# Will this change to a Trainium2 kernel pass its check?

The kernel runs 3 model parts in a row (gemma, jetmoe, whisper) on the 8 cores of one Trainium2 chip. It is written with Tile and Bass and kept as a source tree under src/, which a build step joins into one file. The check builds it, runs it in the instruction-level simulator with the race detector on, and compares the outputs with a reference. The source before the change passes.

## The change

~~~diff
--- a/src/common/plan.py
+++ b/src/common/plan.py
@@ -115,8 +115,8 @@
         "shared_rows": (6, 7),
         "gathered": (1, 2, 3, 4, 5, 7),
         "cut": ({"vector": 0, "scalar": 1}, {"vector": 2, "scalar": 3}, {"vector": 4}, {"scalar": 5}),
-        "turned": ((6, 7), (6, 7), (0, 1), (4, 5)),
-        "sums": ({"vector": 2, "scalar": 3}, {"vector": 6, "scalar": 7}, {"vector": 0}, {"scalar": 1}),
+        "turned": ((6, 7), (6, 7), (6, 7), (6, 7)),
+        "sums": ({"vector": 0, "scalar": 1}, {"vector": 2, "scalar": 3}, {"vector": 0}, {"scalar": 1}),
     },
     "whisper": {
         "ln_rows": 5,
--- a/src/gemma/down.py
+++ b/src/gemma/down.py
@@ -3,7 +3,7 @@
 from src.common.matmul import accumulate, scaled_sum
 from src.common.norms import square_sum
 from src.common.types import ALU, P, SP
-from src.gemma.config import COLS, NG, NT, ROOT_D
+from src.gemma.config import COLS, D, NG, ROOT_D
 from src.gemma.oproj import scale
 ORDER = [(r, g, j) for some in (range(6), (6, 7)) for g in range(NG) for r in some for j in range(3)]
 def down(k, t):
@@ -19,7 +19,10 @@
     own = k.x1[:, t, :]
     scaled_sum(k.nc, own, k.y2[t % 2][:], scale(k, t, "z"), own)
     k.ex_out.everyone(k.out_all[t][:], own, **slots(1)).wait()
-def store(k):
-    tiles = [(k.out[P * t : P * t + P, :], k.out_all[t][:].rearrange("p r c -> p (r c)")) for t in range(NT)]
-    store_on_root(k, {SP: tiles})
+def store(k, tiles):
+    moves = []
+    for t in tiles:
+        rows, out = k.out_all[t][:].rearrange("p r c -> p (r c)"), k.out[P * t : P * t + P, :]
+        moves += [(out[:, c : c + 768], rows[:, c : c + 768]) for c in range(0, D, 768)]
+    store_on_root(k, {SP: moves})
 
--- a/src/jetmoe/combine.py
+++ b/src/jetmoe/combine.py
@@ -48,10 +48,10 @@
 def copy_sums(k, g):
     for cols, ob, name in sum_places(k, g):
         copy(k.nc, DVE if name == "vector" else ACT, k.near[in_batch(g)[0]][0:OWN, 0, cols], ob)
-def sum_batch(k, i, arrival):
+def sum_batch(k, i):
     for g in BATCHES[i]:
         start_sums(k, g)
-    arrival.wait()
+    k.arrivals[i].wait()
     for g in BATCHES[i]:
         finish_sums(k, g)
         copy_sums(k, g)
--- a/src/jetmoe/config.py
+++ b/src/jetmoe/config.py
@@ -34,6 +34,7 @@
 DOWN_BANKS = ((0, 3), (3, 3), (6, 2), (8, 2), (10, 3), (13, 3))
 CUT_BANKS, TURN_BANKS, SUM_BANKS = (BANKS["jetmoe"][name] for name in ("cut", "turned", "sums"))
 BATCHES = ((0,), (1,), (2, 3))
+LAST = 2
 IN_SBUF = (2, 4, 8)
 DOWN = (
     [(r, 2, 0, 16) for r in range(0, 10, 2)]
--- a/src/jetmoe/down.py
+++ b/src/jetmoe/down.py
@@ -3,8 +3,8 @@
 from src.common.steps import critical, step
 from src.common.types import ACT, BF16, DVE, N_CORES, P, ts
 from src.jetmoe.config import (
-    BATCHES, COMPLETE, CUT_BANKS, DOWN, DOWN_BANKS, GROUPS, NF, N_BANKS, N_GROUPS, N_PIECES, PER_BANK, SEND_BEHIND, SUMS,
-    TB, TURN_BANKS, WIN, in_batch,
+    COMPLETE, CUT_BANKS, DOWN, DOWN_BANKS, GROUPS, LAST, NF, N_BANKS, N_GROUPS, N_PIECES, PER_BANK, SEND_BEHIND, SUMS, TB,
+    TURN_BANKS, WIN, in_batch,
 )
 from src.jetmoe.routed import slots_matmul
 from src.jetmoe.shared import shared_down_products, take_shared_rows
@@ -69,13 +69,18 @@
     src, dst = k.bank[TURN_BANKS[g][u]][:].bitcast(BF16)[:, 0:width], k.y_send[i][:, u, at : at + width]
     step(getattr(k.nc, name), [(p.turned[g], u + 1)], lambda: copy(k.nc, (DVE, ACT)[u], dst, src), p.rows[g])
 def rows_done(k, p):
-    done = {(p.rows[groups[-1]], 2): [k.y_send[i]] for i, groups in enumerate(BATCHES)}
     slots = k.ring.holding(2 * N_PIECES, 2 * N_PIECES + len(DOWN))
-    done[p.rows[N_GROUPS - 1], 2] += [k.yw, k.const.ident, k.hid, *k.bank, *slots]
-    done[p.sent, TB] = [k.s_send, k.hs_all, k.wsd]
-    return done
+    b = k.bank
+    return {
+        (p.sent, TB): [k.s_send, k.hs_all, k.wsd],
+        (p.rows[0], 2): [k.y_send[0], b[0], b[1]],
+        (p.rows[1], 2): [k.y_send[1], b[2], b[3], b[6], b[7], k.const.ident],
+        (p.full[3], 1): [k.hid, *slots],
+        (p.cut[2], 1): [b[4], k.yw],
+        (p.cut[3], 1): [b[5], k.yw],
+    }
 SHARED_BEHIND = {n: n - 1 for n in range(1, TB + 1)}
-TURN_BEHIND = {COMPLETE[0] + 2: (0,), COMPLETE[1] + 1: (1,), COMPLETE[2]: (2, 3)}
+TURN_BEHIND = {COMPLETE[0] + 2: 0, COMPLETE[1] + 1: 1}
 def down_section(k, p):
     with critical(k, "down", rows_done(k, p)):
         for n in range(len(DOWN)):
@@ -83,14 +88,22 @@
             if n in SHARED_BEHIND:
                 see_hidden(k, p, N_BANKS)
                 shared_down_products(k, p, SHARED_BEHIND[n])
-            for g in TURN_BEHIND.get(n, ()):
-                turn_windows(k, p, g)
+            if n in TURN_BEHIND:
+                turn_windows(k, p, TURN_BEHIND[n])
         take_shared_rows(k, p)
         for name in ("vector", "scalar"):
-            for some in ((0,), (1,), (2, 3)):
-                for g in some:
-                    cut_windows(k, p, g, name)
-                for g in some:
+            for g in range(N_GROUPS):
+                cut_windows(k, p, g, name)
+                if g in TURN_BEHIND.values():
                     copy_rows(k, p, g, name)
         k.nc.gpsimd.wait_ge(p.freed, SEND_BEHIND)
+def last_rows_section(k, p):
+    some = [g for g in range(N_GROUPS) if g not in TURN_BEHIND.values()]
+    tiles = [k.y_send[LAST], k.yw, k.const.ident, *(k.bank[b] for b in {b for g in some for b in TURN_BANKS[g]})]
+    with critical(k, "last_rows", {(p.rows[N_GROUPS - 1], 2): tiles}):
+        for g in some:
+            turn_windows(k, p, g)
+        for name in ("vector", "scalar"):
+            for g in some:
+                copy_rows(k, p, g, name)
 
--- a/src/jetmoe/order.py
+++ b/src/jetmoe/order.py
@@ -3,12 +3,12 @@
 from src.jetmoe.combine import (
     collect, owned_mask, owned_positions, owned_products, send_rows, sum_batch, weigh_rows, weigh_turn,
 )
-from src.jetmoe.config import BATCHES, BLOCKS_BEFORE, ND, RING, TB
+from src.jetmoe.config import BLOCKS_BEFORE, LAST, ND, RING, TB
 from src.jetmoe.dispatch import (
     evacuate_gathered, evacuate_tile, gather_tile, norm_scale, slot_scales, slot_scales_prepare, sum_squares,
     transpose_tile,
 )
-from src.jetmoe.down import down_section
+from src.jetmoe.down import down_section, last_rows_section
 from src.jetmoe.loads import keep_own_rows, load_own_gates, load_shared
 from src.jetmoe.overflow import dense, load_flag, overflow_counts, overflow_flag, overflow_limits, overflow_product
 from src.jetmoe.plan import open_exchange, place_early, place_experts, place_routed, place_send, place_start
@@ -93,13 +93,17 @@
     place_send(k)
 def rows(k):
     down_section(k, k.p)
-    k.map.free(*(f"slot{i}" for i in range(RING)), "routed", "sg", "hs_all")
+    k.map.free(*(f"slot{i}" for i in range(RING)), "sg", "hs_all")
     shared_rows_exchange(k)
-    k.arrivals = [send_rows(k, i) for i in range(len(BATCHES))]
-def finish_batch(k, i, hand_on):
-    sum_batch(k, i, k.arrivals[i])
-    hand_on(k, i)
-    collect(k, i)
+    k.arrivals = [send_rows(k, i) for i in range(LAST)]
+def last_rows(k):
+    last_rows_section(k, k.p)
+    k.map.free("routed")
+    k.arrivals.append(send_rows(k, LAST))
+    for i in range(LAST):
+        collect(k, i)
+    sum_batch(k, LAST)
+    collect(k, LAST)
 def end(k):
     k.ex.settle()
     k.map.free("rows", "early", "send", "arrive")
--- a/src/schedule.py
+++ b/src/schedule.py
@@ -5,18 +5,18 @@
 from src.gemma.down import output_columns, store as store_gemma
 from src.gemma.plan import place_output
 from src.gemma.order_mlp import down_tile, end as end_gemma, first_units, last_share, other_units
-from src.jetmoe.combine import store
-from src.jetmoe.config import BATCHES, D as D_JETMOE, EARLY, OWN, RING, TB, batch_columns
+from src.jetmoe.combine import store, sum_batch
+from src.jetmoe.config import D as D_JETMOE, EARLY, LAST, OWN, RING, TB, batch_columns
 from src.jetmoe.loads import load_gates, load_ring, weight_pieces
 from src.jetmoe.order import (
-    begin_start, end, fall_back, finish_batch, first_part, fourth_part, gather, last_tiles, load_counts, projections, rows,
+    begin_start, end, fall_back, first_part, fourth_part, gather, last_rows, last_tiles, load_counts, projections, rows,
     second_part, shared_tile, third_part, turn_half,
 )
 from src.jetmoe.plan import add_slots, place_gates, place_last_bank, place_ring
 from src.whisper.config import D as D_WHISPER
 from src.whisper.loads import load_first
 from src.whisper.order import (
-    before_x, cross_half, first_norm, first_residual, mlp_half as whisper_mlp, queries, self_attention,
+    background, before_x, cross_half, first_norm, first_residual, mlp_half as whisper_mlp, queries, self_attention,
 )
 from src.whisper.plan import open_exchange, place_first, place_late, place_middle, place_small, place_x
 def early_pieces(j, end):
@@ -64,10 +64,11 @@
     load_counts(j)
     end_gemma(g)
 def jetmoe(g, j, w):
+    store_gemma(g, range(NT - 1))
     look_back(g.nc, [g.out_all[NT - 1]])
     add_slots(j, RING)
     load_ring(j, EARLY, RING)
-    store_gemma(g)
+    store_gemma(g, [NT - 1])
     last_tiles(j)
     g.map.free("rows")
     j.map.free("hidden")
@@ -85,11 +86,14 @@
     rows(j)
     place_first(w)
     load_first(w)
-    place_middle(w)
     w.warm = Warm(w, j.warm.zeros)
     before_x(w)
-    for i in range(len(BATCHES)):
-        finish_batch(j, i, hand_on)
+    for i in range(LAST):
+        sum_batch(j, i)
+        hand_on(j, i)
+    last_rows(j)
+    place_middle(w)
+    background(w)
     end(j)
 def whisper(j, w):
     open_exchange(w)
--- a/src/whisper/order.py
+++ b/src/whisper/order.py
@@ -22,11 +22,12 @@
     k.nc.scalar.preload_act_table_set("natural_log_exp_and_others")
     constants(k)
     core_registers(k)
+    feature_columns(k, k.rowsA, k.lnA, k.map.bank("ln_rows", [P, NK, 2]))()
+    qkv_bias(k)
+def background(k):
     k.bg = Background(k, kv_units(k), reads)
     k.late = late_loads(k)
     k.middle = middle_loads(k)
-    feature_columns(k, k.rowsA, k.lnA, k.map.bank("ln_rows", [P, NK, 2]))()
-    qkv_bias(k)
 def first_norm(k):
     load_second(k, ln1_normalize(k))
     k.warm(5, 4)
~~~

## Review

The change splits the JetMoE down section of src/jetmoe/down.py in two and moves bank numbers in src/common/plan.py. What do the current lines of src/jetmoe/down.py wait for and increment?

~~~text
$ cat -n src/jetmoe/down.py | sed -n '1,80p'
1	import concourse.bass as bass
2	from src.common.matmul import copy
3	from src.common.steps import critical, step
4	from src.common.types import ACT, BF16, DVE, N_CORES, P, ts
5	from src.jetmoe.config import (
6	    BATCHES, COMPLETE, CUT_BANKS, DOWN, DOWN_BANKS, GROUPS, NF, N_BANKS, N_GROUPS, N_PIECES, PER_BANK, SEND_BEHIND, SUMS,
7	    TB, TURN_BANKS, WIN, in_batch,
8	)
9	from src.jetmoe.routed import slots_matmul
10	from src.jetmoe.shared import shared_down_products, take_shared_rows
11	def down_place(blk):
12	    return next((b, blk - first) for b, (first, n) in enumerate(DOWN_BANKS) if first <= blk < first + n)
13	def down_matmul(k, w, fb, blk):
14	    b, slot = down_place(blk)
15	    return slots_matmul(
16	        k, SUMS.one(k.bank[b:], slot), w, k.hid[:, fb, :],
17	        first=fb == 0, start=fb == 0 and slot == 0, stop=fb == NF - 1,
18	    )
19	def down_order(n):
20	    _, rows, col, cols = DOWN[n]
21	    groups = [GROUPS[g] for g in range(N_GROUPS) if COMPLETE[g] == n]
22	    spans = [range(first - col, first - col + count) for first, count in groups] or [range(cols)]
23	    return [(a, c) for span in spans for a in range(rows) for c in span]
24	def see_hidden(k, p, banks):
25	    if banks > p.seen:
26	        k.nc.tensor.wait_ge(p.upped, banks)
27	        p.seen = banks
28	def down_pieces(k, p, pieces):
29	    for n in pieces:
30	        row, _, col, cols = DOWN[n]
31	        piece = k.ring.take(k.nc.tensor, 2 * N_PIECES + n)
32	        order = down_order(n)
33	        ends = {sum(GROUPS[g]) - 1: p.full[g] for g in range(N_GROUPS) if COMPLETE[g] == n}
34	        for a, c in order:
35	            fb, blk = row + a, col + c
36	            need = max(down_place(blk)[0], fb // PER_BANK) + 1
37	            see_hidden(k, p, need)
38	            mm = down_matmul(k, piece[:, ts(a * cols + c, P)], fb, blk)
39	            sems = [ends[blk]] if fb == NF - 1 and blk in ends else []
40	            p.signal(mm, *(sems + [p.freed] * ((a, c) == order[-1])))
41	def cut_windows(k, p, g, name):
42	    if name not in CUT_BANKS[g]:
43	        return
44	    nc, b = k.nc, CUT_BANKS[g][name]
45	    at, n = DOWN_BANKS[b]
46	    getattr(nc, name).wait_ge(p.full[g], 1)
47	    sums = SUMS.of_bank(k.bank[b], n)
48	    for c in range(N_CORES):
49	        src = sums[:, :, bass.ds(k.start_of[c], WIN)].rearrange("p a (u r) -> p a u r", u=2)
50	        dst = k.yw[:, at : at + n, :, c, :]
51	        last = nc.vector.tensor_copy(dst, src) if name == "vector" else nc.scalar.copy(dst, src)
52	    last.then_inc(p.cut[g], 1)
53	def turn_windows(k, p, g):
54	    nc, ident = k.nc, k.const.ident
55	    first, n = GROUPS[g]
56	    nc.tensor.wait_ge(p.cut[g], len(CUT_BANKS[g]))
57	    if g == 0:
58	        nc.tensor.wait_ge(p.sent, TB)
59	    elif TURN_BANKS[g] == TURN_BANKS[g - 1]:
60	        nc.tensor.wait_ge(p.rows[g - 1], 2)
61	    for u, b in enumerate(TURN_BANKS[g]):
62	        tb = k.bank[b][:].bitcast(BF16)
63	        for a in range(n):
64	            mm = nc.tensor.transpose(tb[:, ts(a, P)], k.yw[:, first + a, u].rearrange("p s r -> p (s r)"), ident[:])
65	            p.signal(mm, *[p.turned[g]] * (a == n - 1))
66	def copy_rows(k, p, g, name):
67	    u, width = ("vector", "scalar").index(name), GROUPS[g][1] * P
68	    i, at = in_batch(g)
69	    src, dst = k.bank[TURN_BANKS[g][u]][:].bitcast(BF16)[:, 0:width], k.y_send[i][:, u, at : at + width]
70	    step(getattr(k.nc, name), [(p.turned[g], u + 1)], lambda: copy(k.nc, (DVE, ACT)[u], dst, src), p.rows[g])
71	def rows_done(k, p):
72	    done = {(p.rows[groups[-1]], 2): [k.y_send[i]] for i, groups in enumerate(BATCHES)}
73	    slots = k.ring.holding(2 * N_PIECES, 2 * N_PIECES + len(DOWN))
74	    done[p.rows[N_GROUPS - 1], 2] += [k.yw, k.const.ident, k.hid, *k.bank, *slots]
75	    done[p.sent, TB] = [k.s_send, k.hs_all, k.wsd]
76	    return done
77	SHARED_BEHIND = {n: n - 1 for n in range(1, TB + 1)}
78	TURN_BEHIND = {COMPLETE[0] + 2: (0,), COMPLETE[1] + 1: (1,), COMPLETE[2]: (2, 3)}
79	def down_section(k, p):
80	    with critical(k, "down", rows_done(k, p)):
~~~

Lines 41 to 70 show cut_windows reading banks and turn_windows waiting for p.cut, p.sent and p.rows. How does critical hand the tiles and the release semaphores to Tile?

~~~text
$ cat -n src/common/steps.py | sed -n '1,80p'
1	from src.common.types import ALU, as_ap
2	def critical(k, name, done):
3	    return k.tc.tile_critical(name=name, done={key: [as_ap(tile) for tile in tiles] for key, tiles in done.items()})
4	def step(engine, waits, issue, raises=None):
5	    for sem, value in waits:
6	        engine.wait_ge(sem, value)
7	    done = issue()
8	    return done if raises is None else done.then_inc(raises, 1)
9	def gated(nc, func, out, gate, up, scale, scratch, sems=None):
10	    scaled, active, other = scratch
11	    pe, dve, act = sems or (None, None, None)
12	    def behind(*waits):
13	        return waits if sems else ()
14	    def multiply(waits, dst, a, b):
15	        step(nc.vector, waits, lambda: nc.vector.tensor_tensor(out=dst, in0=a, in1=b, op=ALU.mult), dve)
16	    multiply(behind((pe, 1)), scaled, gate, scale)
17	    step(nc.scalar, behind((dve, 1)), lambda: nc.scalar.activation(out=active, in_=scaled, func=func), act)
18	    multiply(behind((pe, 2)), other, up, scale)
19	    multiply(behind((act, 1), (dve, 2)), out, active, other)
~~~

steps.py line 3 shows critical passing each (semaphore, value) with its tiles as done to tile_critical. What bank tables, batches and piece order does src/jetmoe/config.py hold?

~~~text
$ cat -n src/jetmoe/config.py | sed -n '1,80p'
1	from src.common.matmul import Accumulators
2	from src.common.plan import BANKS
3	from src.common.types import EIGHT, N_CORES, P
4	T = 512
5	TB = T // P
6	D = 2048
7	ND = D // P
8	E = 8
9	F = 2816
10	NF = F // P
11	FS = 1408
12	FSL = FS // N_CORES
13	FSA, FSB = P, FSL - P
14	FSJ = FSL // 16
15	DSL = D // N_CORES
16	OWN = T // N_CORES
17	QOWN = OWN // TB
18	EPS = 1e-5
19	CAP = 168
20	WIN = 32
21	STRIDE = 170
22	PER_BANK = 3
23	SUMS = Accumulators(PER_BANK, CAP, STRIDE)
24	N_BANKS = 8
25	UNIT = 2048
26	PIECE = 2 * UNIT
27	N_PIECES = ND * F // PIECE
28	BLOCKS_PER_PIECE = PIECE // P
29	RING = 11
30	EARLY = 5
31	BLOCKS_BEFORE = 11
32	GROUPS = ((0, 6), (6, 4), (10, 3), (13, 3))
33	N_GROUPS = len(GROUPS)
34	DOWN_BANKS = ((0, 3), (3, 3), (6, 2), (8, 2), (10, 3), (13, 3))
35	CUT_BANKS, TURN_BANKS, SUM_BANKS = (BANKS["jetmoe"][name] for name in ("cut", "turned", "sums"))
36	BATCHES = ((0,), (1,), (2, 3))
37	IN_SBUF = (2, 4, 8)
38	DOWN = (
39	    [(r, 2, 0, 16) for r in range(0, 10, 2)]
40	    + [(r, 4, 0, 6) for r in range(10, 22, 4)]
41	    + [(r, 6, 6, 4) for r in range(10, 22, 6)]
42	    + [(r, 4, 10, 6) for r in range(10, 22, 4)]
43	)
44	COMPLETE = (7, 9, 12, 12)
45	SEND_BEHIND = 2 * N_PIECES + COMPLETE[1]
46	def input_shard_spec():
47	    return {
48	        "w_gate": (EIGHT, None, None),
49	        "w_up": (EIGHT, None, None),
50	        "w_down": (EIGHT, None, None),
51	        "w_sg": (None, EIGHT),
52	        "w_su": (None, EIGHT),
53	        "w_sd": (None, EIGHT),
54	    }
55	def batch_columns(i):
56	    first, (last, n) = GROUPS[BATCHES[i][0]][0], GROUPS[BATCHES[i][-1]]
57	    return slice(first * P, (last + n) * P)
58	def batch_width(i):
59	    return batch_columns(i).stop - batch_columns(i).start
60	def in_batch(g):
61	    i = next(i for i, groups in enumerate(BATCHES) if g in groups)
62	    return i, GROUPS[g][0] * P - batch_columns(i).start
~~~

The bank numbers come from a BANKS table that the change edits. What do the first lines of src/common/plan.py name for the three kernels?

~~~text
$ cat -n src/common/plan.py | sed -n '1,80p'
1	SBUF_BYTES = 212_832
2	BANK_BYTES = 2048
3	N_BANKS = 8
4	def _stack(base, sizes):
5	    spans = {}
6	    for name, size in sizes.items():
7	        spans[name] = (base, size)
8	        base += size
9	    return spans
10	def _end(spans, name):
11	    return sum(spans[name])
12	_GEMMA = _stack(
13	    0,
14	    {
15	        "hid0": 18432,
16	        "hid1": 18432,
17	        "hid2": 18432,
18	        "hid3": 18432,
19	        "wo": 9216,
20	        "h2": 18432,
21	        "wr": 9216,
22	        "w0": 24576,
23	        "w1": 24576,
24	        "w2": 24576,
25	        "work": 22400,
26	        "keep": 4288,
27	        "gates": 256,
28	    },
29	)
30	_ALL = {"const": (_end(_GEMMA, "gates"), 1568)}
31	_GEMMA["w1_down"] = (_GEMMA["w1"][0], 8064)
32	_GEMMA["rows"] = (_GEMMA["w2"][0], 18432)
33	_GEMMA["mine"] = (_end(_GEMMA, "rows"), 4736)
34	def _slots(*places):
35	    spans = [(_GEMMA[name][0] + offset + 8192 * i, 8192) for name, offset, count in places for i in range(count)]
36	    return {f"slot{i}": span for i, span in enumerate(spans)}
37	_JETMOE = {
38	    **_slots(("w1", 8064, 2), ("wr", 0, 1), ("hid0", 0, 2), ("hid1", 0, 2), ("hid2", 0, 2), ("hid3", 0, 2)),
39	    "shared": (_GEMMA["work"][0], 16896),
40	    "early": (_GEMMA["work"][0] + 16896, 5504),
41	    "gates": _GEMMA["gates"],
42	    "route": (_GEMMA["h2"][0], 4512),
43	    "hidden": (_GEMMA["h2"][0], 3200),
44	    "zeros": (_GEMMA["wr"][0] + 8192, 1024),
45	    "hs_all": (_GEMMA["hid3"][0] + 16384, 11264),
46	    "arrive": (_GEMMA["h2"][0], 8192),
47	    "near": (_GEMMA["h2"][0] + 8192, 10240),
48	    "xT": (_GEMMA["w0"][0], 16384),
49	    "routed": (_GEMMA["w0"][0], 16384),
50	    "rows": (_GEMMA["w0"][0] + 16384, 16256),
51	    "sg": (_GEMMA["rows"][0], 14784),
52	    "temp": (_GEMMA["mine"][0], 3584),
53	    "keep": _GEMMA["keep"],
54	    "send": (_GEMMA["work"][0], 8192),
55	    "dense_a": (_GEMMA["hid3"][0] + 16384, 11264),
56	    "dense_b": (_GEMMA["rows"][0], 11264),
57	    "dense_w": (_GEMMA["h2"][0], 18432),
58	}
59	def _on(name, offset, size):
60	    return (_JETMOE[name][0] + offset, size)
61	_WHISPER = {
62	    "x": (_end(_JETMOE, "temp"), 2560),
63	    "load1": _on("sg", 0, 18432),
64	    "load2": _on("hs_all", 0, 11264),
65	    "load3": _on("shared", 8192, 8704),
66	    "keep": _on("keep", 0, 4288),
67	    "temp": _on("temp", 0, 3584),
68	    "w_mid": _on("slot5", 0, 18432),
69	    "w_up": _on("slot7", 0, 18432),
70	    "w_down": _on("slot3", 0, 18432),
71	    "memT": _on("slot9", 0, 16384),
72	    "kv": _on("routed", 0, 16384),
73	    "land": _on("slot0", 0, 16384),
74	    "small": _on("slot2", 0, 8192),
75	    "residual": _on("early", 0, 5504),
76	    "late1": _on("rows", 0, 12288),
77	    "residual2": _on("rows", 12288, 3968),
78	    "late2": _on("arrive", 0, 8192),
79	}
80	PLAN = {"all": _ALL, "gemma": _GEMMA, "jetmoe": _JETMOE, "whisper": _WHISPER}
~~~

The bank table of src/common/plan.py is in its later lines. Which banks does each step name there?

~~~text
$ cat -n src/common/plan.py | sed -n '81,150p'
81	BANKS = {
82	    "gemma": {
83	        "xT": (0, 1, 6),
84	        "k": 2,
85	        "v": 3,
86	        "q": (4, 5),
87	        "rot": 7,
88	        "scores": 6,
89	        "pT": 1,
90	        "mix": 7,
91	        "g_a2": 0,
92	        "g_m2": 2,
93	        "y": (2, 3),
94	        "row_y": 1,
95	        "row_x": 7,
96	        "row_z": 0,
97	        "sum_y": 0,
98	        "sum_x": 6,
99	        "sum_z": 0,
100	        "x1T": 0,
101	        "r2": 6,
102	        "w_gate": (4, 2),
103	        "w_up": (5, 3),
104	        "w_gate_section": (0, 2, 4),
105	        "w_up_section": (1, 3, 5),
106	        "y2": (6, 7),
107	    },
108	    "jetmoe": {
109	        "route": 5,
110	        "weigh": 4,
111	        "all": tuple(range(N_BANKS)),
112	        "x_turned": 6,
113	        "shared": 0,
114	        "shared_turned": 6,
115	        "shared_rows": (6, 7),
116	        "gathered": (1, 2, 3, 4, 5, 7),
117	        "cut": ({"vector": 0, "scalar": 1}, {"vector": 2, "scalar": 3}, {"vector": 4}, {"scalar": 5}),
118	        "turned": ((6, 7), (6, 7), (0, 1), (4, 5)),
119	        "sums": ({"vector": 2, "scalar": 3}, {"vector": 6, "scalar": 7}, {"vector": 0}, {"scalar": 1}),
120	    },
121	    "whisper": {
122	        "ln_rows": 5,
123	        "b_qkv": 4,
124	        "hT": (7, 5),
125	        "x_own": 3,
126	        "qk": 6,
127	        "v": 7,
128	        "qkT": 5,
129	        "qkcT": 7,
130	        "self_scores": (6, 5, 7),
131	        "self_pT": 6,
132	        "self_mix": 5,
133	        "memT": (0, 1),
134	        "kv": (2, 3, 4),
135	        "kv_last": (6, 7),
136	        "columns": (5, 6),
137	        "gram": 7,
138	        "cq_rows": 0,
139	        "cq_gb": 5,
140	        "cq": 7,
141	        "cqT": 7,
142	        "cqcT": 5,
143	        "cross_scores": (0, 3),
144	        "cross_pT": (0, 1, 3, 4),
145	        "norm": 0,
146	        "cross_mix": (2, 5),
147	        "upgb": 4,
148	        "x2T": 7,
149	        "up": (0, 1, 2, 3, 4),
150	        "spread3": 6,
~~~

Which SBUF regions does src/jetmoe/plan.py place for routed, send, rows, arrive and early?

~~~text
$ cat -n src/jetmoe/plan.py | sed -n '1,80p'
1	from src.common.arena import Space
2	from src.common.ring import Ring
3	from src.common.types import F32, I32, N_CORES, P
4	from src.jetmoe.config import (
5	    BATCHES, CAP, D, DSL, E, FSJ, FSL, IN_SBUF, ND, NF, N_BANKS, OWN, PIECE, RING, T, TB, batch_width,
6	)
7	def place_gates(k):
8	    k.gates = k.map.tile("gates", "gates", [P, TB, E])
9	    k.gT16 = k.map.tile("gates", "gT16", [P, ND])
10	def place_early(k):
11	    m: Space = k.map
12	    k.ws = m.tile("shared", "ws", [P, 2, ND, FSL])
13	    k.wsd = m.tile("shared", "wsd", [P, FSJ, DSL])
14	    k.gates_own = m.tile("early", "gates_own", [OWN, E])
15	    k.lower = m.tile("early", "lower", [P, P])
16	    k.iota1 = m.tile("early", "iota1", [P, CAP], F32)
17	    k.before = m.tile("early", "before", [P, E + 1])
18	    k.pair = m.tile("early", "pair", [P, OWN])
19	    k.is_mine = m.tile("early", "is_mine", [P, E], F32)
20	    k.total = m.tile("early", "total", [P, E])
21	    k.gT = m.tile("early", "gT", [P, ND], F32)
22	    k.pos1 = m.tile("early", "pos1", [P, TB, E], F32)
23	    k.pick = m.tile("early", "pick", [P, TB, CAP])
24	    k.starts = m.tile("early", "starts", [1, E + 1], I32)
25	    k.weigh = m.tile("early", "weigh", [P, 2, OWN])
26	    k.groups = m.tile("early", "groups", [P, N_CORES + 1])
27	    k.limit = m.tile("early", "limit", [N_CORES + 1, 1], F32)
28	    k.flag = m.tile("early", "flag", [1, 1], I32)
29	    k.ssq = m.tile("early", "ssq", [P, TB], F32)
30	    k.rstd = m.tile("early", "rstd", [P, TB], F32)
31	def place_ring(k):
32	    k.ring = Ring(k.sems, RING)
33	def add_slots(k, end):
34	    for n in range(len(k.ring.slots), end):
35	        k.ring.slots.append(k.map.tile(f"slot{n}", f"slot{n}", [P, PIECE]))
36	def place_start(k):
37	    m = k.map
38	    k.xT = m.tile("xT", "xT", [P, ND, T])
39	    k.sx = m.tile("rows", "sx", [P, D])
40	    k.hT = m.tile("rows", "hT", [P, ND, CAP])
41	    k.hsT = m.tile("rows", "hsT", [P, 2, T])
42	    k.s_send = m.tile("rows", "s_send", [P, TB, DSL])
43	    k.slot_rstd = m.tile("rows", "slot_rstd", [P, CAP], F32)
44	    k.hs_last = m.tile("rows", "hs_last", [P, FSL])
45	    k.sg_last = m.tile("rows", "sg_last", [P, FSL], F32)
46	    k.bank = [None, *(m.bank("all", [P, 512], turn=i) for i in range(1, N_BANKS))]
47	def place_last_bank(k):
48	    k.bank[0] = k.map.bank("all", [P, 512])
49	def place_experts(k):
50	    m = k.map
51	    k.hs_all = m.tile("hs_all", "hs_all", [P, FSJ, T])
52	    k.y_recv = [m.tile("arrive", f"y_recv{i}", [P, 2, batch_width(i)]) for i in range(len(BATCHES))]
53	    k.near, k.far = [], []
54	    for i, in_sbuf in enumerate(IN_SBUF):
55	        n, rows = batch_width(i), T - in_sbuf * OWN
56	        k.near.append(m.tile("near", f"near{i}", [P, in_sbuf // 2, n]))
57	        k.far.append([k.nc.dram_tensor(f"far{i}", [rows, n], k.near[i].dtype)] if rows else [])
58	    k.sg = m.tile("sg", "sg", [P, NF, CAP], F32)
59	def place_routed(k):
60	    k.map.free("xT")
61	    k.hid = k.map.tile("routed", "hid", [P, NF, CAP])
62	    k.yw = k.map.tile("routed", "yw", [P, ND, 2, N_CORES, 16])
63	def place_send(k):
64	    k.map.free("shared")
65	    k.y_send = [k.map.tile("send", f"y_send{i}", [P, 2, batch_width(i)]) for i in range(len(BATCHES))]
66	def open_exchange(k, *hand_over):
67	    landing = [k.hs_all, k.sx[0:OWN, :], *k.y_recv, *k.near, *(far for fars in k.far for far in fars), *hand_over]
68	    k.ex = k.net.open(landing, sends=3 + 2 * len(BATCHES) + len(hand_over) * 2, lanes=7)
~~~

Which regions do place_first, place_middle and place_late of src/whisper/plan.py take, and do they include the bytes of routed?

~~~text
$ cat -n src/whisper/plan.py | sed -n '1,80p'
1	from src.common.arena import Space
2	from src.common.types import F32, N_CORES, P
3	from src.whisper.config import CW, D, HF, NF, NK, NM, T, TC, UP
4	def place_x(k):
5	    k.x_landing = k.map.tile("x", "x", [P, D])
6	    k.x = k.x_landing[0:T, :]
7	def place_first(k):
8	    m: Space = k.map
9	    k.w_qkv = [m.tile("load1", "w_" + n, [P, NK, CW]) for n in "qkv"]
10	    k.w_ck = [m.tile("load1", f"w_ck{n}", [P, 5, 320]) for n in range(2)]
11	    k.b_qkv = m.tile("load1", "b_qkv", [1, 3, CW])
12	    k.b_ck = m.tile("load1", "b_ck", [1, 320])
13	    k.rowsO = m.tile("load1", "rowsO", [3, CW])
14	    k.b_cq = m.tile("load1", "b_cq", [1, CW])
15	    k.mem = [m.tile("load2", f"mem{f}", [P, D]) for f in range(4)]
16	    k.b_cv = m.tile("load2", "b_cv", [1, 320])
17	    k.w_oO = m.tile("load3", "w_oO", [P, N_CORES, CW])
18	    k.w_oC = m.tile("load3", "w_oC", [P, 2, CW])
19	    k.rowsA = m.tile("load3", "rowsA", [2, D])
20	    k.rowsB = m.tile("load3", "rowsB", [4, D])
21	    k.b_qkvb = m.tile("keep", "b_qkvb", [T, 3, CW])
22	    k.lnA = m.tile("keep", "lnA", [P, NK, 2], F32)
23	    k.lnB = m.tile("keep", "lnB", [P, NK, 4])
24	    k.mask = m.tile("keep", "mask", [T, T])
25	    k.second = m.tile("keep", "second", [1, 2])
26	    k.eps = m.tile("keep", "eps", [P, 1], F32)
27	    k.QA, k.QB, k.QC = (m.tile("keep", n, [P, 120]) for n in ("QA", "QB", "QC"))
28	    k.every16 = m.tile("keep", "every16", [P, 16])
29	    k.b_ckf = m.tile("keep", "b_ckf", [P, 3], F32)
30	    k.b_cvb = m.tile("keep", "b_cvb", [P, 320])
31	    k.own = m.tile("keep", "own", [80, 2, 7], F32)
32	    k.xb = m.tile("keep", "xb", [80, 2, T], F32)
33	    k.upGB = m.tile("keep", "upGB", [P, NM, 2], F32)
34	    k.xn = m.tile("temp", "xn", [T, D])
35	    k.qk = m.tile("temp", "qk", [T, 2, CW])
36	    k.v = m.tile("temp", "v", [T, CW])
37	def place_middle(k):
38	    m = k.map
39	    k.mem += [m.tile("w_mid", f"mem{f}", [P, D]) for f in (4, 5)]
40	    k.w_cq = m.tile("w_mid", "w_cq", [P, NK, CW])
41	    k.w_cv = [m.tile("w_mid", f"w_cv{n}", [P, 5, 320]) for n in range(2)]
42	    k.w_coO = m.tile("w_mid", "w_coO", [P, N_CORES, CW])
43	    k.w_up = m.tile("w_up", "w_up", [P, NK, UP])
44	    k.w_coC = m.tile("w_up", "w_coC", [64, 4, CW])
45	    k.b_up = m.tile("w_up", "b_up", [1, UP])
46	    k.w_down = m.tile("w_down", "w_down", [P, NM, D])
47	    k.P = [m.tile(region, f"P{j}", [120, 2 * HF]) for j, region in enumerate(("w_up", "w_down"))]
48	    k.memT = m.tile("memT", "memT", [P, NK, HF])
49	    k.kn = m.tile("kv", "kn", [P, 2 * HF])
50	    k.vn = m.tile("kv", "vn", [P, NF, 320])
51	    k.kco = m.tile("kv", "kco", [P, HF])
52	def place_small(k):
53	    m = k.map
54	    k.hT = m.tile("small", "hT", [P, NK, T])
55	    k.sP = m.tile("small", "sP", [T, 3, T])
56	    k.qkT = m.tile("small", "qkT", [P, 2, T])
57	    k.qkcT = m.tile("small", "qkcT", [64, 2, T])
58	    k.sPT = [m.tile("small", f"sPT{n}", [T, 2 - n, T]) for n in range(2)]
59	    k.mixO = m.tile("small", "mixO", [P, T])
60	    k.mixC = m.tile("small", "mixC", [32, T])
61	    k.s_mx, k.s_nm, k.s_sum, k.s_rl = (m.tile("small", "s_" + n, [T, 3], F32) for n in ("mx", "nm", "sum", "rl"))
62	    k.sel = m.tile("small", "sel", [120, 2, P])
63	    k.tok = m.tile("small", "tok", [120, 2, T])
64	    k.tokC = m.tile("small", "tokC", [120, TC])
65	def place_late(k):
66	    m = k.map
67	    k.PT = m.tile("late1", "PT", [P, 12, 240])
68	    k.cq_rows = m.tile("late1", "cq_rows", [2, 2, CW])
69	    k.row_of = m.tile("late1", "row_of", [2, 2, T])
70	    k.cq_gb = m.tile("late1", "cq_gb", [T, 2, CW], F32)
71	    k.cq = m.tile("late1", "cq", [T, CW])
72	    k.c_mx, k.c_nm, k.c_rl = (m.tile("late1", n, [120, 2], F32) for n in ("c_mx", "c_nm", "c_rl"))
73	    k.c_sum = m.tile("late1", "c_sum", [120, 3], F32)
74	    k.c_R = m.tile("late1", "c_R", [120, 2, T])
75	    k.c_RC = m.tile("late1", "c_RC", [120, TC])
76	    k.norm = m.tile("late1", "norm", [P, T + TC], F32)
77	    k.cmixO = m.tile("late1", "cmixO", [P, T])
78	    k.cmixC = m.tile("late1", "cmixC", [64, TC])
79	    k.res3 = m.tile("late1", "res3", [T, CW], F32)
80	    k.spread3 = m.tile("late2", "spread3", [P, 2, T], F32)
~~~

The whisper plan puts the kv region over routed, and both routed tiles are placed there until last_rows frees them. The two sections signal, among others, through p.full, p.cut, p.turned and p.rows. How does src/jetmoe/routed.py allot them?

~~~text
$ cat -n src/jetmoe/routed.py | sed -n '1,75p'
1	from src.common.ring import Blocks, Signals
2	from src.common.steps import critical, step
3	from src.common.types import AF, ALU, P
4	from src.jetmoe.config import (
5	    BLOCKS_BEFORE, BLOCKS_PER_PIECE, ND, NF, N_BANKS, N_GROUPS, N_PIECES, PER_BANK, SUMS, TB,
6	)
7	from src.jetmoe.dispatch import evacuate_gathered
8	from src.jetmoe.shared import shared_activate, shared_turn
9	class Pipeline:
10	    def __init__(self, k):
11	        for name in ("started", "tile3", "blocks", "gated", "upped", "filled", "summed", "sent"):
12	            setattr(self, name, k.sems.one(name))
13	        for name in ("full", "cut", "turned", "rows"):
14	            setattr(self, name, k.sems.many(name, N_GROUPS))
15	        self.freed = k.ring.freed
16	        self.seen = 0
17	        self.signal = Signals()
18	def slots_matmul(k, out, lhsT, rhs, first, **how):
19	    if first:
20	        return k.nc.tensor.matmul(out, lhsT, rhs, skip_group_check=True, **how)
21	    reg = k.shape_reg
22	    return k.nc.tensor.matmul(
23	        out.shape_from_register(reg), lhsT, rhs.shape_from_register(reg), skip_group_check=True, **how
24	    )
25	class Projection:
26	    def __init__(self, k, p, phase):
27	        self.k, self.p, self.phase = k, p, phase
28	        self.blocks = Blocks(k.ring, k.nc.tensor, phase * N_PIECES, N_PIECES, BLOCKS_PER_PIECE)
29	    def run(self, order, before=()):
30	        k, p, phase = self.k, self.p, self.phase
31	        before = dict(before)
32	        for j, f in order:
33	            w = self.blocks.at(j * NF + f, P)
34	            before.pop((j, f), lambda: None)()
35	            b, slot = divmod(f, PER_BANK)
36	            mm = slots_matmul(
37	                k, SUMS.one(k.bank, f), w, k.hT[:, j, :],
38	                first=j == 0, start=j == 0 and slot == 0, stop=j == ND - 1,
39	            )
40	            sems = [p.started] if (phase, j, f) == (1, 0, 0) else []
41	            if j == ND - 1 and (slot == PER_BANK - 1 or f == NF - 1):
42	                sems.append(p.filled)
43	            p.signal(mm, *sems, *self.blocks.used(j * NF + f))
44	        assert not before
45	FIRST_ROWS = ((1, 2, 3), (4, 5, 0), (6, 7))
46	def gate_projection(k, p):
47	    wait = k.nc.tensor.wait_ge
48	    groups = [[f for b in banks for f in range(PER_BANK * b, min(PER_BANK * b + PER_BANK, NF))] for banks in FIRST_ROWS]
49	    order = [(j, f) for group in groups for j in range(2) for f in group]
50	    order += [(j, f) for j in range(2, ND) for f in range(NF)]
51	    def finish_shared():
52	        shared_turn(k, TB - 1, k.hs_last, p)
53	        wait(p.blocks, ND - 1 - BLOCKS_BEFORE)
54	    Projection(k, p, 0).run(order, {(0, groups[1][0]): finish_shared, (0, groups[2][0]): lambda: wait(p.tile3, 4)})
55	def gate_banks():
56	    for b in range(N_BANKS):
57	        yield b, slice(PER_BANK * b, min(PER_BANK * (b + 1), NF))
58	def activate_gate(k, p):
59	    for b, fs in gate_banks():
60	        src, dst = SUMS.of_bank(k.bank[b], fs.stop - fs.start), k.sg[:, fs, :]
61	        step(k.nc.scalar, [(p.filled, b + 1)], lambda: k.nc.scalar.activation(dst, src, AF.Silu), p.gated)
62	def multiply_up(k, p):
63	    for b, fs in gate_banks():
64	        src, dst, sg = SUMS.of_bank(k.bank[b], fs.stop - fs.start), k.hid[:, fs, :], k.sg[:, fs, :]
65	        waits = [(p.filled, N_BANKS + b + 1)]
66	        step(k.nc.vector, waits, lambda: k.nc.vector.tensor_tensor(dst, src, sg, ALU.mult), p.upped)
67	def gate_section(k, p):
68	    nc = k.nc
69	    slots = k.ring.holding(0, N_PIECES)
70	    used = [k.hsT, k.hs_last, k.sg_last, k.rstd, k.const.ident, k.sg, k.hT, k.gT, k.slot_rstd, *k.bank]
71	    with critical(k, "gate", {(p.tile3, 4): used + slots}):
72	        k.shape_reg = nc.tensor.shape_register(0)
73	        nc.tensor.move_shape([k.shape_reg], [[(1, k.n_slots)]])
74	        shared_activate(k, TB - 1, p)
75	        evacuate_gathered(k, range(BLOCKS_BEFORE, ND - 1), signal=p.blocks)
~~~

Which documentation lines under docs describe done of tile_critical?

~~~text
$ grep -rnE 'done=|tile_critical' docs
(library or docs, not printed)
~~~

The docs search pointed to 02-tile.md lines 118 to 160 for done. Do values of semaphores carry from one section to the next?

~~~text
$ cat -n docs/trainium-docs/programming-models/02-tile.md | sed -n '118,165p'
(library or docs, not printed)
~~~

The page says that values are counted from the section's entry: Tile adds to the body's own waits what a listed semaphore already counted. The new hazard is that last_rows waits for cut[2], cut[3] and rows[1], which the first section lists. Do the remaining rules limit this to semaphores of the same section's done?

~~~text
$ cat -n docs/trainium-docs/programming-models/02-tile.md | sed -n '166,205p'
(library or docs, not printed)
~~~

down.py line 26 waits for upped, which line 66 of routed.py raises in the up section. Does the up section list upped among its done keys?

~~~text
$ cat -n src/jetmoe/routed.py | sed -n '71,120p'
71	    with critical(k, "gate", {(p.tile3, 4): used + slots}):
72	        k.shape_reg = nc.tensor.shape_register(0)
73	        nc.tensor.move_shape([k.shape_reg], [[(1, k.n_slots)]])
74	        shared_activate(k, TB - 1, p)
75	        evacuate_gathered(k, range(BLOCKS_BEFORE, ND - 1), signal=p.blocks)
76	        gate_projection(k, p)
77	        activate_gate(k, p)
78	def up_section(k, p):
79	    wait = k.nc.tensor.wait_ge
80	    freed_by_act = {(0, PER_BANK * b): lambda b=b: wait(p.gated, b + 1) for b in range(N_BANKS)}
81	    slots = k.ring.holding(N_PIECES, 2 * N_PIECES)
82	    done = {(p.started, 1): [k.hid, *k.bank, *slots], (p.upped, N_BANKS): [k.sg, k.hT]}
83	    with critical(k, "up", done):
84	        Projection(k, p, 1).run([(j, f) for j in range(ND) for f in range(NF)], freed_by_act)
85	        multiply_up(k, p)
~~~

The up section lists upped at line 82 of routed.py, and the passing down section waits for upped with plain counts and does not list it, so in that section its count stays plain. What does the check give for the changed kernel?

## Verdict

1. The change moves the turns and copies of groups 2 and 3 into a section last_rows, releases tiles of the down section earlier, delays place_middle and background, and splits the Gemma store.
2. Banks: whisper takes 4 and 5 early. Their last readers are the cuts of groups 2 and 3, which raise the listed cut[2] and cut[3]. Banks 0 to 3 are cut before rows[0] and rows[1] reach 2. The late turns use 6 and 7, behind rows[1] and then rows[2], so they share no bank with the sums or with whisper's early 4 and 5.
3. SBUF: hid and the slots end with full[3], raised by the last matmul of piece 12. yw lies in routed, which is freed after last_rows and before kv is placed there. place_first takes sg, hs_all, the rest of shared, keep and temp.
4. The heaviest risk is that last_rows waits for cut[2], cut[3] and rows[1], listed by the first section. If Tile added their counts it would hang. The passing source waits likewise in down for upped, listed by up, so the counts likely stay plain. late_loads and middle_loads were not opened and stay open, with low weight.

Forecast: passes.

## The check

~~~text
tile_stack_gemma_jetmoe_whisper_b.py: 50 modules, 3221 lines
Relative error of output 0 in the simulator: 7.878e-03
Relative error of output 1 in the simulator: 8.921e-03
Relative error of output 2 in the simulator: 1.002e-02
1 passed
~~~

## What the pass rests on

The check passed, so the plain counts in the waits of last_rows for cut[2], cut[3] and rows[1] held. The change puts groups 2 and 3 both on banks 6 and 7 in one raw section. Does the wait for rows[2] in turn_windows alone keep the turn of group 3 off the banks that group 2 is copied from?

The changed table turns group 3 into banks 6 and 7, which group 2 has just filled; before, they had banks 4 and 5 and banks 0 and 1. Inside last_rows Tile adds no order between body instructions, so PE's wait for rows[2] >= 2 at line 60 of the old down.py holds the transposes of group 3 until the DVE copy of bank 6 and the ACT copy of bank 7 are done. Without it, the transposes write banks that the copies of group 2 read, and the race detector should report a RaceCondition on one of these banks.

~~~diff
--- a/src/jetmoe/down.py
+++ b/src/jetmoe/down.py
@@ -56,7 +56,7 @@
     nc.tensor.wait_ge(p.cut[g], len(CUT_BANKS[g]))
     if g == 0:
         nc.tensor.wait_ge(p.sent, TB)
-    elif TURN_BANKS[g] == TURN_BANKS[g - 1]:
+    elif g < 3 and TURN_BANKS[g] == TURN_BANKS[g - 1]:
         nc.tensor.wait_ge(p.rows[g - 1], 2)
     for u, b in enumerate(TURN_BANKS[g]):
         tb = k.bank[b][:].bitcast(BF16)
~~~

The build should succeed, and the simulator should stop the run, likely with a PsumBankConflict between a PE transpose of group 3 and the DVE copy of group 2 in PSUM bank 6.

~~~text
tile_stack_gemma_jetmoe_whisper_b.py: 50 modules, 3221 lines
E   concourse.bass_interp.WorkerRaceCondition: Worker process crashed during simulation: 2 (exit code 1), 3 (exit code 1), 6 (exit code 1), 8 (exit code 1)
E   Worker 2 raised bass_rust.PsumBankConflict: PSUM bank conflict (core 1): DVE READ(jetmoe_all_109_4106) and the earlier PE WRITE(jetmoe_all_109_4106) both use PSUM bank 6, partitions 0-31, and nothing orders them: the earlier instruction is PE instruction #4889 and engine DVE is only synchronized with PE instructions through #4883. Two engines may not access one 2048-byte PSUM bank within the same 32-partition quadrant at the same time, reads included and whether or not their bytes overlap (here partitions 0-127 on PE and 0-127 on DVE): the bank is one single-ported RAM per partition and the hardware does not arbitrate. On trn2 the NEFF runs to completion and NRT reports TRAINIUM_NC_ERROR_TYPE_PSUM_COLLISION (NRT_EXEC_COMPLETED_WITH_ERR, code 1004), a colliding read can return corrupted data and a colliding Activation or DVE write is mostly dropped; measured for every pairing of a PE write, an Activation read or write and a DVE read or write in one block, clean across quadrants and across banks. Order the two with a semaphore wait, or put them on different banks. (neuron-cc's sche
E   Prior Instruction I-7607 :  PE Matmult out=[dt.bfloat16@jetmoe_all_109_4106_set+256:[[1024, 128], [1, 128]]] in=[dt.bfloat16@all_ident_539_set:[[128, 128], [1, 128]], dt.bfloat16@jetmoe_yw_5903_set+3840:[[4096, 128], [1, 128]]] start_tensor_calc=True stop_tensor_calc=True is_transpose=True tile_size=(128, 128) tile_position=(0, 0)  update:S[turned3]++1 layer=timed_kernel
E   Current Instruction I-7612 : DVE TensorCopy wait:S[turned2]>=1 out=[dt.bfloat16@jetmoe_y_send2_6299_set:[[1536, 128], [1, 384]]] in=[dt.bfloat16@jetmoe_all_109_4106_set:[[1024, 128], [1, 384]]]  update:S[rows2]++1 layer=timed_kernel
E   Prior WRITE AP: PhysicalAccessPattern(ap=[[1024, 128], [1, 128]], offset=256, dtype=dt.bfloat16, dynamic_ap_info=None, memref='jetmoe_all_109_4106', memsetref='jetmoe_all_109_4106_set', shape_register=None, bass_ap=None)
E   Current READ AP: PhysicalAccessPattern(ap=[[1024, 128], [1, 384]], offset=0, dtype=dt.bfloat16, dynamic_ap_info=None, memref='jetmoe_all_109_4106', memsetref='jetmoe_all_109_4106_set', shape_register=None, bass_ap=None)
E   Prior Instruction Traceback:
E     File "test_sim_stack_gemma_jetmoe_whisper_b.py", line 1161, in test_tile_stack_gemma_jetmoe_whisper_b
E       _rtest()
E     File "test_sim_stack_gemma_jetmoe_whisper_b.py", line 867, in test_tile_stack_gemma_jetmoe_whisper_b
E       _ret = tile_stack_gemma_jetmoe_whisper_b_kernel(tc, ins, outs)
E     File "src/main.py:17, in tile_stack_gemma_jetmoe_whisper_b_kernel
E       schedule__run_program(*layers)
E     File "src/schedule.py:115, in schedule__run_program
E       schedule__jetmoe_to_whisper(j, w)
E     File "src/schedule.py:94, in schedule__jetmoe_to_whisper
E       jetmoe_order__last_rows(j)
E     File "src/jetmoe/order.py:100, in jetmoe_order__last_rows
E       jetmoe_down__last_rows_section(k, k.p)
E     File "src/jetmoe/down.py:105, in jetmoe_down__last_rows_section
E       jetmoe_down__turn_windows(k, p, g)
E     File "src/jetmoe/down.py:64, in jetmoe_down__turn_windows
E       mm = nc.tensor.transpose(tb[:, common_types__ts(a, common_types__P)], k.yw[:, first + a, u].rearrange("p s r -> p (s r)"), ident[:])
E   Current Instruction Traceback:
E     File "test_sim_stack_gemma_jetmoe_whisper_b.py", line 1161, in test_tile_stack_gemma_jetmoe_whisper_b
E       _rtest()
E     File "test_sim_stack_gemma_jetmoe_whisper_b.py", line 867, in test_tile_stack_gemma_jetmoe_whisper_b
E       _ret = tile_stack_gemma_jetmoe_whisper_b_kernel(tc, ins, outs)
E     File "src/main.py:17, in tile_stack_gemma_jetmoe_whisper_b_kernel
E       schedule__run_program(*layers)
E     File "src/schedule.py:115, in schedule__run_program
E       schedule__jetmoe_to_whisper(j, w)
E     File "src/schedule.py:94, in schedule__jetmoe_to_whisper
E       jetmoe_order__last_rows(j)
E     File "src/jetmoe/order.py:100, in jetmoe_order__last_rows
E       jetmoe_down__last_rows_section(k, k.p)
E     File "src/jetmoe/down.py:108, in jetmoe_down__last_rows_section
E       jetmoe_down__copy_rows(k, p, g, name)
E     File "src/jetmoe/down.py:70, in jetmoe_down__copy_rows
E       common_steps__step(getattr(k.nc, name), [(p.turned[g], u + 1)], lambda: common_matmul__copy(k.nc, (common_types__DVE, common_types__ACT)[u], dst, src), p.rows[g])
...
E       common_steps__step(getattr(k.nc, name), [(p.turned[g], u + 1)], lambda: common_matmul__copy(k.nc, (common_types__DVE, common_types__ACT)[u], dst, src), p.rows[g])
E     File "src/common/matmul.py:14, in common_matmul__copy
E       return nc.vector.tensor_copy(out, in_) if engine == common_types__DVE else nc.scalar.copy(out=out, in_=in_)
E   (The other workers' errors are in this exception's `raised`, and on stderr.)
1 failed
~~~

## Why

In the changed kernel TURN_BANKS puts all four groups on banks 6 and 7. In last_rows_section of src/jetmoe/down.py, PE's wait for rows[2] >= 2 in turn_windows holds group 3's transposes until group 2's DVE and ACT copies have each raised rows[2]. With that wait removed for group 3, worker 2 raised PsumBankConflict on bank 6: nothing ordered the DVE copy waiting for turned2 and an earlier PE transpose raising turned3. The runs do not isolate the early releases, the later placements or the split Gemma store.

In both passing versions, a group turned into its predecessor's banks waited for two increments of that predecessor's rows semaphore; dropping this wait for group 3 failed.

Read before the verdict: src/jetmoe/down.py:1-80, src/common/steps.py:1-80, src/jetmoe/config.py:1-80, src/common/plan.py:1-80, src/common/plan.py:81-150, src/jetmoe/plan.py:1-80, src/whisper/plan.py:1-80, src/jetmoe/routed.py:1-75, docs/trainium-docs/programming-models/02-tile.md:118-165, docs/trainium-docs/programming-models/02-tile.md:166-205, src/jetmoe/routed.py:71-120.
